# Will this change to a Trainium2 kernel pass its check?

The kernel runs 3 model parts in a row (unet, mamba780, pythia1b) on the 8 cores of one Trainium2 chip. It is written with Tile and Bass and kept as a source tree under src/, which a build step joins into one file. The check builds it, runs it in the instruction-level simulator with the race detector on, and compares the outputs with a reference. The source before the change passes.

## The change

~~~diff
--- a/src/common/arena.py
+++ b/src/common/arena.py
@@ -1,7 +1,7 @@
 from contextlib import contextmanager
 from src.common.kernel import BF, F32, P
 BASE, END = 16512, 229344
-SIZES = dict(CONST=8192, UW=33280, UG=23040, UA=19968, MO=9216, PK=49152, MA=27648, MW=28928, YT=7680, SPARE=5600)
+SIZES = dict(CONST=8192, UW=33280, UG=23040, UA=19968, MO=9216, PK=49152, MA=27648, MW=29568, YT=7680, SPARE=4960)
 START, _at = {}, BASE
 for _name, _size in SIZES.items():
     START[_name] = _at
--- /dev/null
+++ b/src/common/warm.py
@@ -0,0 +1,4 @@
+def warm(k, n, bank):
+    for _ in range(n):
+        k.pe.matmul(bank[:], k.sb["eye_bf"][:], k.sb["warm"][:])
+
--- a/src/mamba/config.py
+++ b/src/mamba/config.py
@@ -6,7 +6,7 @@
 CHUNKS = 10
 EXTRA = 4
 FOLD = ((0, 10, 128), (1, 11, 96), (8, 12, 16), (9, 13, 16))
-Z, U, BC, DT, WIDTH = 0, 384, 768, 1024, 1030
+Z, U, BC, DT, DT_END, WIDTH = 0, 384, 768, 1024, 1030, 1056
 EPS = 1e-5
 MASK = -(2.0**100)
 EIGHT = ("core_a", "core_b", "hbm")
--- a/src/mamba/prep.py
+++ b/src/mamba/prep.py
@@ -2,7 +2,7 @@
 from src.common.consts import repeat_table, second_table
 from src.common.kernel import ALU, BF
 from src.common.stream import RING, TURN, ring
-from src.mamba.config import FOLD, MASK
+from src.mamba.config import DT_END, FOLD, MASK
 from src.mamba.plan import L_BC, L_BCX, L_DT, L_DTX, L_U, L_UX, L_Z, L_ZX, vectors
 NVEC = 13
 def columns_begin(k):
@@ -56,11 +56,12 @@
     for i in (L_Z, L_ZX, L_U, L_UX, L_BC, L_BCX, L_DT, L_DTX):
         v.wait_ge(ring(k, i), TURN * (i // RING + 1))
     for ch in range(10):
-        v.tensor_scalar(s["win"][:, ch], s["win"][:, ch], s["gcol"][:, ch : ch + 1], None, ALU.mult).then_inc(k.sem("mp.w"), 1)
+        w = s["win"][:, ch, 0:DT_END]
+        v.tensor_scalar(w, w, s["gcol"][:, ch : ch + 1], None, ALU.mult).then_inc(k.sem("mp.w"), 1)
 def repeats(k):
     s, v = k.sb, k.dve
     v.wait_ge(k.sem("mp.w"), 10)
     for ch, x, rows in FOLD:
-        w = s["win"][0:rows, ch]
-        v.scalar_tensor_tensor(w, s["win"][0:rows, x], s["gcol"][0:rows, x : x + 1], w, ALU.mult, ALU.add).then_inc(k.sem("mp.w"), 1)
+        w = s["win"][0:rows, ch, 0:DT_END]
+        v.scalar_tensor_tensor(w, s["win"][0:rows, x, 0:DT_END], s["gcol"][0:rows, x : x + 1], w, ALU.mult, ALU.add).then_inc(k.sem("mp.w"), 1)
 
--- a/src/mamba/proj.py
+++ b/src/mamba/proj.py
@@ -1,5 +1,5 @@
 from src.common.exchange import arrival
-from src.mamba.config import CHUNKS, DT, MINE, WIDTH, Z
+from src.mamba.config import CHUNKS, DT, DT_END, MINE, Z
 from src.mamba.norm import GATHER
 def begin(k):
     for piece, value in (("A", 48), ("F", 96), ("B", 48)):
@@ -10,7 +10,7 @@
     s, pe = k.sb, k.pe
     for i in range(3):
         for ch in range(CHUNKS):
-            mm = pe.matmul(bank[:, 6 * i : 6 * i + 6], s["yT"][:, ch, 128 * i : 128 * i + 128], s["win"][:, ch, DT:WIDTH], start=(ch == 0), stop=(ch == 9))
+            mm = pe.matmul(bank[:, 6 * i : 6 * i + 6], s["yT"][:, ch, 128 * i : 128 * i + 128], s["win"][:, ch, DT:DT_END], start=(ch == 0), stop=(ch == 9))
     mm.then_inc(k.sem("mj.pe"), 1)
 def channels(k, bank, first):
     for ch in range(CHUNKS):
--- a/src/pythia/plan.py
+++ b/src/pythia/plan.py
@@ -8,7 +8,7 @@
 PLAN += pack("MA", 0, [("kp", (P, TOK, HEAD), BF)])
 PLAN += pack("UW", 0, [("wup", (P, CHUNKS, 128 * UP), BF)])
 PLAN += [("wdown", (P, UP, 2048), BF, "MW", 0), ("pwo", (P, 2, 2048), BF, "MW", 32768)]
-PLAN += pack("SPARE", 4352, [("prow", (NROWS, 128), BF), ("pcol", (P, NROWS), F32), ("rot", (64, 64), BF)])
+PLAN += pack("SPARE", 3712, [("prow", (NROWS, 128), BF), ("pcol", (P, NROWS), F32), ("rot", (64, 64), BF)])
 PLAN += pack("UA", 2560, [("xrow", (TOK, 128 * OWN), BF)])
 PLAN += pack("UA", 6400, [
     ("xh", (TOK, 128 * OWN), BF), ("xT", (P, CHUNKS, TOK), BF), ("ha", (P, CHUNKS, TOK), BF), ("hm", (P, CHUNKS, TOK), BF), ("pgain", (P, 4, CHUNKS, TOK), BF),
--- a/src/schedule.py
+++ b/src/schedule.py
@@ -1,6 +1,7 @@
 from src.common import arena, stream
 from src.common.exchange import PIECES, arrival, on_rank0_wait, sends_done
 from src.common.kernel import BF
+from src.common.warm import warm
 from src.common.tables import EXP, GELU, SILU, load_table
 from src.mamba import conv as m_conv, decay, gate, norm, output as m_output, plan as mamba, prep, proj, ssd
 from src.pythia import attention as p_attention, ffn, norm as p_norm, output as p_output, plan as pythia, prep as p_prep, qkv as p_qkv
@@ -17,24 +18,25 @@
     load.vectors(k)
     k.act.wait_ge(arrival(k, 0, "B"), 16)
     prep.dmas(k)
+    warm(k, 12, k.ps[7])
     conv.convolve1(k)
     after_gather(k, 0)
-    stream.issue(k, unet.L_C2, weights[unet.L_C2 : unet.EARLY])
-    stream.issue(k, pythia.L_KP, pythia.early(k))
+    stream.issue(k, unet.L_C2, weights[unet.L_C2 : unet.L_KS])
     conv.block2(k)
     prep.columns(k, k.ps[7])
     prep.diagonals(k)
     after_gather(k, 1)
-    stream.issue(k, unet.L_KS, weights[unet.EARLY :])
-    inputs = mamba.loads(k)
-    stream.issue(k, mamba.L_Z, inputs[0:2])
+    stream.issue(k, unet.L_KS, weights[unet.L_KS :])
+    stream.issue(k, pythia.L_KP, pythia.early(k))
+    warm(k, 12, k.ps[0])
     conv.convolve2(k)
     conv.block3(k)
     p_prep.dmas(k)
     after_gather(k, 2)
-    stream.issue(k, mamba.L_U, inputs[2:])
+    stream.issue(k, mamba.L_Z, mamba.loads(k))
     stream.issue(k, mamba.L_O, mamba.output_loads(k))
     stream.issue(k, pythia.L_K, pythia.resident(k, "k"))
+    warm(k, 14, k.ps[7])
     attention.run(k)
     conv.send(k, 3, "gB", 256)
     prep.gains(k)
@@ -42,66 +44,61 @@
     k.pe.wait_ge(k.sem("un.h"), 8)
     p_prep.columns(k, k.ps[5])
     p_prep.keys(k, (k.ps[0], k.ps[1]))
-    after_gather(k, 3)
-    stream.issue(k, pythia.L_Q, pythia.resident(k, "q"))
     output.project(k)
+    warm(k, 16, k.ps[7])
 def mamba_layer(k, y0):
     b = k.ps
     after_gather(k, 4)
-    stream.issue(k, pythia.L_V, pythia.resident(k, "vp"))
+    stream.issue(k, pythia.L_Q, pythia.resident(k, "qvp"))
     stream.issue(k, pythia.L_UP0, pythia.up(k, 0))
     stream.issue(k, pythia.L_UP1, pythia.up(k, 1))
     k.pe.wait_ge(k.sem("pk.ac"), 6)
     output.turn_rows(k)
     norm.squares(k)
     proj.begin(k)
-    got = output.send_rows(k, y0)
     proj.dt(k, b[0])
+    norm.sums(k, b[7])
     proj.channels(k, b[3], 384)
-    norm.sums(k, b[7])
-    for x in range(2):
-        proj.channels(k, b[1 + x], 768 + 128 * x)
+    proj.channels(k, b[1], 768)
+    decay.steps(k, b[0])
+    decay.cumulate(k, b[0])
+    decay.fades(k, 0, b[7])
+    proj.channels(k, b[2], 896)
+    decay.fades(k, 1, b[0])
     norm.spread(k, b[6])
-    decay.steps(k, b[0])
     m_conv.pad(k)
-    m_conv.scale(k, 2)
-    decay.cumulate(k, b[0])
-    for x in range(2):
+    for x in (2, 0, 1):
         m_conv.scale(k, x)
-    for m in (1, 2):
-        proj.channels(k, b[3 + m], 384 + 128 * m)
-    decay.fades(k, 0, b[7])
+    proj.channels(k, b[4], 512)
+    decay.fades(k, 2, b[7])
+    proj.channels(k, b[5], 640)
+    decay.fades(k, 3, b[0])
+    for x in (3, 4):
+        m_conv.scale(k, x)
+    m_conv.taps(k, 0)
+    decay.fades(k, 4, b[7])
+    m_conv.taps(k, 1)
     proj.gate(k, b[6], 2, "mn.dv", 2)
     gate.copy_z(k, 2, b[6])
-    for x in (3, 4):
-        m_conv.scale(k, x)
-    decay.fades(k, 1, b[0])
-    m_conv.taps(k, 0)
-    m_conv.taps(k, 1)
-    proj.gate(k, b[6], 1, "mg.z", 1)
-    decay.fades(k, 2, b[7])
-    gate.copy_z(k, 1, b[6])
-    m_conv.taps(k, 2)
-    decay.fades(k, 3, b[0])
-    proj.gate(k, b[6], 0, "mg.z", 2)
-    gate.copy_z(k, 0, b[6])
-    decay.fades(k, 4, b[7])
-    m_conv.taps(k, 3)
-    m_conv.taps(k, 4)
+    got = output.send_rows(k, y0)
+    for x in (2, 3, 4):
+        m_conv.taps(k, x)
     load_table(k, SILU)
     for x in range(5):
         m_conv.activate(k, x)
+    ssd.link(k, b[7])
+    proj.gate(k, b[6], 1, "mg.z", 1)
+    gate.copy_z(k, 1, b[6])
+    ssd.turn(k)
+    ssd.values(k)
     k.pe.wait_ge(k.sem("mf.ac"), 16)
     m_output.residual24(k, b[0])
-    k.pe.wait_ge(k.sem("mg.z"), 3)
-    m_output.residual(k, b[6])
+    proj.gate(k, b[6], 0, "mg.z", 2)
+    gate.copy_z(k, 0, b[6])
+    m_output.residual(k, b[3])
     k.sp.wait_ge(k.sem("mo.xp"), 1)
     k.sp.wait_ge(k.sem("mj.pe"), 9)
-    weights = pythia.last(k)
-    stream.issue(k, pythia.L_PO, weights[0:2])
-    ssd.link(k, b[7])
-    ssd.turn(k)
-    ssd.values(k)
+    stream.issue(k, pythia.L_PO, pythia.last(k)[0:2])
     gate.silu(k, 2)
     ssd.states(k, b[7], b[0])
     for c in (1, 0):
--- a/src/unet/load.py
+++ b/src/unet/load.py
@@ -34,6 +34,7 @@
     v.memset(s["ones_bf"][:], 1.0)
     v.memset(s["inv64"][:], 1.0 / 64)
     v.memset(s["neghalf"][:], -0.5)
+    v.memset(s["warm"][:], 0.0)
     v.memset(s["vec"][:, ZERO, :], 0.0)
     for g in ("gA", "gB"):
         v.memset(s[g][:, :, COL - 1 : COL], 0.0)
--- a/src/unet/plan.py
+++ b/src/unet/plan.py
@@ -48,12 +48,13 @@
     ("rec0", (P, 512), F32, "UA", 14944),
     ("rec1", (P, 128), F32, "UA", 16992),
     ("inv64", (P, 128), BF, "CONST", 3072),
+    ("warm", (P, 512), BF, "MA", 26496),
     ("neghalf", (P, 128), F32, "CONST", 3456),
     ("pt", (P, 2, 4, 512), BF, "UG", 0),
     ("ptc", (P, 4, 512), BF, "MA", 12288),
     ("yT", (P, CHUNKS, 384), BF, "YT", 0),
 ]
-L_C1, L_C2, L_Q, L_QS, L_K, EARLY, L_KS, L_V, L_VS, L_O = 0, 3, 6, 7, 8, 9, 10, 11, 12, 13
+L_C1, L_C2, L_Q, L_QS, L_K, L_KS, L_V, L_VS, L_O, EARLY = 0, 3, 6, 7, 8, 9, 10, 11, 12, 13
 LOADS = 14
 def _rows(dst, src):
     by = src.rearrange("(r q) n -> r q n", q=160)
~~~

## Review

The diff reorders src/schedule.py most heavily: stream issues, decay.fades calls, proj.gate calls, ssd.link and m_output.residual all move. What stands before and after those moved calls in the first part of the unchanged file, and which banks do they use?

~~~text
$ cat -n src/schedule.py | sed -n '8,87p'
8	def after_gather(k, n):
9	    k.sp.wait_ge(arrival(k, n, "B"), 16 * (n // 2 + 1))
10	def unet_layer(k):
11	    load.dmas(k)
12	    weights = unet.loads(k)
13	    stream.issue(k, 0, weights[0 : unet.L_C2])
14	    load.turn(k)
15	    prep.columns_begin(k)
16	    conv.block1(k)
17	    load.vectors(k)
18	    k.act.wait_ge(arrival(k, 0, "B"), 16)
19	    prep.dmas(k)
20	    conv.convolve1(k)
21	    after_gather(k, 0)
22	    stream.issue(k, unet.L_C2, weights[unet.L_C2 : unet.EARLY])
23	    stream.issue(k, pythia.L_KP, pythia.early(k))
24	    conv.block2(k)
25	    prep.columns(k, k.ps[7])
26	    prep.diagonals(k)
27	    after_gather(k, 1)
28	    stream.issue(k, unet.L_KS, weights[unet.EARLY :])
29	    inputs = mamba.loads(k)
30	    stream.issue(k, mamba.L_Z, inputs[0:2])
31	    conv.convolve2(k)
32	    conv.block3(k)
33	    p_prep.dmas(k)
34	    after_gather(k, 2)
35	    stream.issue(k, mamba.L_U, inputs[2:])
36	    stream.issue(k, mamba.L_O, mamba.output_loads(k))
37	    stream.issue(k, pythia.L_K, pythia.resident(k, "k"))
38	    attention.run(k)
39	    conv.send(k, 3, "gB", 256)
40	    prep.gains(k)
41	    prep.repeats(k)
42	    k.pe.wait_ge(k.sem("un.h"), 8)
43	    p_prep.columns(k, k.ps[5])
44	    p_prep.keys(k, (k.ps[0], k.ps[1]))
45	    after_gather(k, 3)
46	    stream.issue(k, pythia.L_Q, pythia.resident(k, "q"))
47	    output.project(k)
48	def mamba_layer(k, y0):
49	    b = k.ps
50	    after_gather(k, 4)
51	    stream.issue(k, pythia.L_V, pythia.resident(k, "vp"))
52	    stream.issue(k, pythia.L_UP0, pythia.up(k, 0))
53	    stream.issue(k, pythia.L_UP1, pythia.up(k, 1))
54	    k.pe.wait_ge(k.sem("pk.ac"), 6)
55	    output.turn_rows(k)
56	    norm.squares(k)
57	    proj.begin(k)
58	    got = output.send_rows(k, y0)
59	    proj.dt(k, b[0])
60	    proj.channels(k, b[3], 384)
61	    norm.sums(k, b[7])
62	    for x in range(2):
63	        proj.channels(k, b[1 + x], 768 + 128 * x)
64	    norm.spread(k, b[6])
65	    decay.steps(k, b[0])
66	    m_conv.pad(k)
67	    m_conv.scale(k, 2)
68	    decay.cumulate(k, b[0])
69	    for x in range(2):
70	        m_conv.scale(k, x)
71	    for m in (1, 2):
72	        proj.channels(k, b[3 + m], 384 + 128 * m)
73	    decay.fades(k, 0, b[7])
74	    proj.gate(k, b[6], 2, "mn.dv", 2)
75	    gate.copy_z(k, 2, b[6])
76	    for x in (3, 4):
77	        m_conv.scale(k, x)
78	    decay.fades(k, 1, b[0])
79	    m_conv.taps(k, 0)
80	    m_conv.taps(k, 1)
81	    proj.gate(k, b[6], 1, "mg.z", 1)
82	    decay.fades(k, 2, b[7])
83	    gate.copy_z(k, 1, b[6])
84	    m_conv.taps(k, 2)
85	    decay.fades(k, 3, b[0])
86	    proj.gate(k, b[6], 0, "mg.z", 2)
87	    gate.copy_z(k, 0, b[6])
~~~

Lines 48 to 87 showed the old order: three proj.gate calls into b[6], fades alternating b[7] and b[0], and send_rows ahead of proj.dt. The remaining part was not shown. What follows m_output.residual and ssd.states in src/schedule.py, and which banks and waits come next?

~~~text
$ cat -n src/schedule.py | sed -n '87,150p'
87	    gate.copy_z(k, 0, b[6])
88	    decay.fades(k, 4, b[7])
89	    m_conv.taps(k, 3)
90	    m_conv.taps(k, 4)
91	    load_table(k, SILU)
92	    for x in range(5):
93	        m_conv.activate(k, x)
94	    k.pe.wait_ge(k.sem("mf.ac"), 16)
95	    m_output.residual24(k, b[0])
96	    k.pe.wait_ge(k.sem("mg.z"), 3)
97	    m_output.residual(k, b[6])
98	    k.sp.wait_ge(k.sem("mo.xp"), 1)
99	    k.sp.wait_ge(k.sem("mj.pe"), 9)
100	    weights = pythia.last(k)
101	    stream.issue(k, pythia.L_PO, weights[0:2])
102	    ssd.link(k, b[7])
103	    ssd.turn(k)
104	    ssd.values(k)
105	    gate.silu(k, 2)
106	    ssd.states(k, b[7], b[0])
107	    for c in (1, 0):
108	        gate.silu(k, c)
109	    ssd.inside(k, 2, b[4])
110	    ssd.carried(k, 2, b[7])
111	    gate.gate(k, 2, b[4])
112	    ssd.inside(k, 1, b[5])
113	    ssd.carried_pe(k, 1, b[0])
114	    ssd.inside(k, 0, b[3])
115	    gate.turn(k, 2, b[6])
116	    ssd.carried_dve(k, 1, b[0])
117	    on_rank0_wait(k, "un.rows", got)
118	    gate.send24(k)
119	    for c, bank, out in ((1, b[5], b[1]), (0, b[3], b[2])):
120	        gate.gate(k, c, bank)
121	        gate.turn(k, c, out)
122	    k.pe.wait_ge(k.sem("mg.out"), 1)
123	    m_output.last24(k, b[4])
124	    p_prep.gains(k)
125	    k.sp.wait_ge(k.sem("un.own"), 16)
126	    m_output.hand_over(k)
127	def pythia_layer(k, y1):
128	    b = k.ps
129	    load_table(k, EXP)
130	    k.pool.wait_ge(k.sem("mo.r"), 32)
131	    gate.send(k)
132	    k.sp.wait_ge(k.sem("mg.r"), 32)
133	    stream.issue(k, pythia.L_DN1, pythia.last(k)[2:])
134	    p_output.begin(k)
135	    p_norm.statistics(k)
136	    p_norm.turn(k, "xh", b[3], "pn.dv", 7)
137	    p_norm.affine(k, 0, "ha", b[3])
138	    p_norm.affine(k, 1, "hm", b[3])
139	    for i, bank in enumerate((b[1], b[2], b[6])):
140	        p_qkv.project(k, i, bank)
141	    p_qkv.finish(k, (b[1], b[2], b[6]), b[0])
142	    p_attention.scores(k, b[4], b[5])
143	    p_attention.softmax(k, b[5])
144	    ffn.up(k, b[7], range(0, 4))
145	    p_attention.turn(k, b[0], b[3])
146	    p_attention.mix(k, b[1])
147	    ffn.up(k, b[7], range(4, 8))
148	    load_table(k, GELU)
149	    ffn.gelu(k, b[7])
150	    p_norm.turn(k, "xrow", b[4], "mo.r", 32)
~~~

Lines 109 to 121 show b[4], b[5] and b[3] reused by ssd.inside, and the diff moves m_output.residual from b[6] to b[3], without the mg.z wait of line 96. Which instructions does src/mamba/output.py emit in residual and residual24, and which semaphores guard the bank?

~~~text
$ cat -n src/mamba/output.py | sed -n '1,60p'
1	from src.common.exchange import to_rank0
2	from src.common.kernel import ALU, AXIS, BF
3	from src.common.stream import RING, TURN, ring
4	from src.mamba.config import EPS, INNER, OUT, OUT_A, OUT_B
5	from src.mamba.plan import L_O
6	PICK = (0, 1, 8, 9)
7	def residual(k, bank):
8	    s, pe = k.sb, k.pe
9	    for c in range(3):
10	        for i, ch in enumerate(PICK):
11	            mm = pe.matmul(bank[:, OUT_B * c : OUT_B * c + OUT_B], s["yT"][:, ch, 128 * c : 128 * c + 128], s["sel"][:, i], start=(i == 0), stop=(i == 3))
12	    mm.then_inc(k.sem("mo.xp"), 1)
13	    k.dve.wait_ge(k.sem("mo.xp"), 1)
14	    k.dve.tensor_copy(s["xb"][:].rearrange("p c n -> p (c n)"), bank[:, 0 : 3 * OUT_B]).then_inc(k.sem("mo.x"), 1)
15	def residual24(k, bank):
16	    s, pe, b, eye = k.sb, k.pe, bank[:].bitcast(BF), k.sb["eye_bf"]
17	    pe.transpose(b[0:24, 0:128], s["x0"][:, 360:384], eye[:])
18	    pe.transpose(b[0:24, 128:160], s["x1"][64:96, 104:128], eye[64:96, 64:96])
19	    for i, ch in enumerate(PICK):
20	        mm = pe.matmul(bank[0:24, 128 : 128 + OUT_B], s["yT"][:, ch, 360:384], s["sel"][:, i], start=(i == 0), stop=(i == 3))
21	    mm.then_inc(k.sem("mo.pe24"), 1)
22	    v = k.dve
23	    v.wait_ge(k.sem("mo.pe24"), 1)
24	    v.tensor_copy(s["x24"][:, 0:OUT_A], b[0:24, 0:OUT_A])
25	    v.tensor_copy(s["x24"][:, OUT_A:OUT], bank[0:24, 128 : 128 + OUT_B]).then_inc(k.sem("mo.dv24"), 1)
26	def scale(k, out, sums, dv, value, pool):
27	    v = k.dve
28	    v.tensor_reduce(out, sums, AXIS.X, ALU.add).then_inc(dv, 1)
29	    v.wait_ge(dv, value - 1)
30	    v.tensor_scalar(out, out, 1.0 / INNER, EPS, ALU.mult, ALU.add).then_inc(dv, 1)
31	    k.pool.wait_ge(dv, value)
32	    k.pool.tensor_tensor(out, out, k.sb["neghalf"][0 : out.shape[0], 0:1], ALU.pow).then_inc(pool, 1)
33	def last24(k, bank):
34	    s, pe, v = k.sb, k.pe, k.dve
35	    pe.wait_ge(ring(k, L_O), TURN * (L_O // RING + 1))
36	    pe.wait_ge(k.sem("mg.r24"), 32)
37	    for kk in range(24):
38	        mm = pe.matmul(bank[0:24, 0:OUT], s["G24"][:, kk], s["wom"][:, kk], start=(kk == 0), stop=(kk == 23))
39	    mm.then_inc(k.sem("mo.pe24"), 1)
40	    v.wait_ge(k.sem("mg.r24"), 32)
41	    scale(k, s["rs24"][:], s["ssg24"][:], k.sem("mo.dv24"), 3, k.sem("mo.pool24"))
42	    v.wait_ge(k.sem("mo.pool24"), 1)
43	    v.wait_ge(k.sem("mo.pe24"), 2)
44	    v.scalar_tensor_tensor(s["y24"][:], bank[0:24, 0:OUT], s["rs24"][:], s["x24"][:], ALU.mult, ALU.add).then_inc(k.sem("mo.dv24"), 1)
45	def hand_over(k):
46	    p, x, y = k.pool, k.sb["xrow"], k.sb["y24"]
47	    p.wait_ge(k.sem("mo.dv24"), 4)
48	    how = dict(remote_sem=k.sem("mo.r"), local_sem=k.sem("mg.l"), repeat="R p c -> S p (R c)")
49	    p.remote_dma_broadcast_einops(x[:, 0 : 8 * OUT_A], y[:, 0:OUT_A], **how)
50	    p.remote_dma_broadcast_einops(x[:, 8 * OUT_A :], y[:, OUT_A:OUT], **how)
51	def block_scale(k, c):
52	    k.dve.wait_ge(k.sem("mg.r"), 32)
53	    scale(k, k.sb["rs"][:, c : c + 1], k.sb["ssg"][:, :, c], k.sem("mo.dv"), 6 - 2 * c, k.sem("mo.pool"))
54	def project(k, c, bank):
55	    s, pe = k.sb, k.pe
56	    pe.wait_ge(k.sem("mg.r"), 32)
57	    for kk in range(24):
58	        mm = pe.matmul(bank[:, 0:OUT], s["G"][:, kk, 128 * c : 128 * c + 128], s["wom"][:, kk], start=(kk == 0), stop=(kk == 23))
59	    mm.then_inc(k.sem("mo.pe"), 1)
60	def evacuate(k, c, bank):
~~~

The diff also moves ssd.link, ssd.turn and ssd.values of src/mamba/ssd.py ahead of the two residuals, so their position against b[3], b[7] and the counts they wait for changes. Which banks, semaphores and counts do link, turn, values, states and inside use?

~~~text
$ cat -n src/mamba/ssd.py | sed -n '1,78p'
1	from src.common.kernel import ALU, BF
2	from src.mamba.config import HEAD, HEADS, MINE
3	def heads(ap):
4	    return ap.rearrange("p (h e) -> p h e", h=HEADS)
5	def over(col, c, n):
6	    return col[:, HEADS * c : HEADS * c + HEADS].unsqueeze(2).to_broadcast([128, HEADS, n])
7	def link(k, bank):
8	    s, pe, a, v = k.sb, k.pe, k.act, k.dve
9	    pe.wait_ge(k.sem("mc.ac"), 2)
10	    for c in range(3):
11	        t = slice(128 * c, 128 * c + 128)
12	        mm = pe.matmul(bank[:, t], s["putT"][:, t], s["getT"][:, t])
13	    mm.then_inc(k.sem("ms.pe"), 1)
14	    a.wait_ge(k.sem("ms.pe"), 1)
15	    a.copy(s["link"][:], bank[:, 0:384]).then_inc(k.sem("ms.ac"), 1)
16	    v.wait_ge(k.sem("ms.ac"), 1)
17	    for c in range(3):
18	        v.wait_ge(k.sem("mf.ac"), 6 * c + 6)
19	        e = s["E"][:, 6 * c : 6 * c + 6]
20	        v.tensor_tensor(e, e, s["link"][:, 128 * c : 128 * c + 128].unsqueeze(1).to_broadcast([128, HEADS, 128]), ALU.mult).then_inc(k.sem("ms.dv"), 1)
21	def turn(k):
22	    s, pe, sp = k.sb, k.pe, k.sem("ms.pe")
23	    b4, b5, eye = k.ps[4][:].bitcast(BF), k.ps[5][:].bitcast(BF), s["eye_bf"]
24	    pe.wait_ge(k.sem("mc.ac"), 5)
25	    for c in range(3):
26	        for m in range(3):
27	            dst = (b4[:, 512 * c : 512 * c + 384] if c < 2 else b5[:, 0:384])[:, 128 * m : 128 * m + 128]
28	            mm = pe.transpose(dst, s["valT"][:, m, 128 * c : 128 * c + 128], eye[:])
29	        if c == 1:
30	            mm.then_inc(sp, 1)
31	    for c in range(2):
32	        mm = pe.transpose(b5[:, 512 + 128 * c : 640 + 128 * c], s["putT"][:, 128 * c : 128 * c + 128], eye[:])
33	    mm.then_inc(sp, 1)
34	def values(k):
35	    s, v, a, sp, dv = k.sb, k.dve, k.act, k.sem("ms.pe"), k.sem("ms.dv")
36	    b4, b5 = k.ps[4][:].bitcast(BF), k.ps[5][:].bitcast(BF)
37	    a.wait_ge(sp, 3)
38	    a.copy(s["put2"][:].rearrange("p c n -> p (c n)"), b5[:, 512:768]).then_inc(k.sem("ms.ac"), 1)
39	    v.wait_ge(sp, 2)
40	    for c in range(2):
41	        v.tensor_tensor(heads(s["vald"][:, c]), heads(b4[:, 512 * c : 512 * c + 384]), over(s["dt"], c, HEAD), ALU.mult).then_inc(dv, 1)
42	    v.wait_ge(k.sem("md.ac"), 7)
43	    for c in range(2):
44	        v.wait_ge(dv, 4 + c)
45	        v.tensor_tensor(heads(s["vald2"][:, c]), heads(s["vald"][:, c]), over(s["de"], c, HEAD), ALU.mult).then_inc(dv, 1)
46	    v.wait_ge(k.sem("ms.ac"), 2)
47	    v.tensor_tensor(heads(s["vald"][:, 2]), heads(b5[:, 0:384]), over(s["dt"], 2, HEAD), ALU.mult).then_inc(dv, 1)
48	def states(k, bank1, bank2):
49	    s, pe, v, sp, dv = k.sb, k.pe, k.dve, k.sem("ms.pe"), k.sem("ms.dv")
50	    pe.wait_ge(dv, 7)
51	    pe.wait_ge(k.sem("ms.ac"), 2)
52	    for c, bank in enumerate((bank1, bank2)):
53	        pe.matmul(bank[:, 0:MINE], s["put2"][:, c], s["vald2"][:, c]).then_inc(sp, 1)
54	    v.wait_ge(sp, 4)
55	    v.tensor_copy(s["S1"][:], bank1[:, 0:MINE]).then_inc(dv, 1)
56	    v.tensor_tensor(heads(s["Rb"][:]), heads(bank1[:, 0:MINE]), over(s["et"], 1, HEAD), ALU.mult).then_inc(dv, 1)
57	    v.wait_ge(sp, 5)
58	    v.wait_ge(dv, 10)
59	    v.tensor_tensor(s["S2"][:], s["Rb"][:], bank2[:, 0:MINE], ALU.add).then_inc(dv, 1)
60	def inside(k, c, bank):
61	    s, pe = k.sb, k.pe
62	    pe.wait_ge(k.sem("ms.dv"), 8)
63	    for m in range(3):
64	        pe.matmul(bank[:, 128 * m : 128 * m + 128], s["valT"][:, m, 128 * c : 128 * c + 128], s["dskip"][:, m], start=(m == 0), stop=False, skip_group_check=True)
65	    for h in range(HEADS):
66	        mm = pe.matmul(bank[:, HEAD * h : HEAD * h + HEAD], s["E"][:, 6 * c + h], s["vald"][:, c, HEAD * h : HEAD * h + HEAD],
67	                       start=False, stop=(h == HEADS - 1), skip_group_check=True)
68	    mm.then_inc(k.sem("ms.pe"), 1)
69	def carried_pe(k, c, bank):
70	    k.pe.wait_ge(k.sem("ms.dv"), 11)
71	    k.pe.matmul(bank[:, 0:MINE], k.sb["getT"][:, 128 * c : 128 * c + 128], k.sb["S2" if c == 2 else "S1"][:]).then_inc(k.sem("ms.pe"), 1)
72	def carried_dve(k, c, bank):
73	    k.dve.wait_ge(k.sem("ms.pe"), 11 - 2 * c)
74	    k.dve.tensor_tensor(heads(k.sb["ysum"][:, c - 1]), heads(bank[:, 0:MINE]), over(k.sb["er"], c, HEAD), ALU.mult).then_inc(k.sem("ms.dv"), 1)
75	def carried(k, c, bank):
76	    carried_pe(k, c, bank)
77	    carried_dve(k, c, bank)
~~~

residual24 reads b[0] on DVE after mo.pe24, and states writes b[0] behind ms.dv 7, which values now raises before residual24. Open: that b[0] order, warm bytes at MA 26496, ps[7] and ps[0] around warm, ring order. Where are "MA", "SPARE", "MW" and ring names placed?

~~~text
$ grep -rnE '"MA"|"SPARE"|"MW"|sem\("m[gd]\.z"\)|"warm"|def (issue|ring|loads|early|copy_z|gate|fades|resident)\(|^RING|^TURN|^L_|k\.ps\[[07]\]' src
src/mamba/proj.py:19:def gate(k, bank, i, sem, value):
src/mamba/decay.py:42:def fades(k, g, bank):
src/mamba/gate.py:3:def copy_z(k, c, bank):
src/mamba/gate.py:6:    k.act.activation(k.sb["sz"][:, c], bank[:, 0:MINE], ACT.Identity, scale=k.sb["rst"][:, c : c + 1]).then_inc(k.sem("mg.z"), 1)
src/mamba/gate.py:8:    k.act.wait_ge(k.sem("mg.z"), 3 - c)
src/mamba/gate.py:10:def gate(k, c, bank):
src/mamba/plan.py:8:PLAN += pack("MW", 0, [("win", (P, KC, WIDTH), BF)])
src/mamba/plan.py:19:PLAN += pack("MA", 0, [("sq", (P, CHUNKS, 384), BF)])
src/mamba/plan.py:20:PLAN += pack("MA", 0, [("sz", (P, 3, MINE), BF), ("mg", (P, 3, MINE), BF), ("gT", (P, 3, 384), BF), ("sqj", (P, MINE), BF)])
src/mamba/plan.py:21:PLAN += pack("MA", 7680, [("Rb", (P, 384), F32), ("uS", (P, 5, 392), BF), ("valT", (P, 3, 384), BF), ("putT", (P, 384), BF), ("getT", (P, 384), BF)])
src/mamba/plan.py:22:PLAN += pack("MA", 16992, [
src/mamba/plan.py:29:L_Z, L_ZX, L_U, L_UX, L_BC, L_BCX, L_DT, L_DTX, L_O = range(FIRST, FIRST + 9)
src/mamba/plan.py:37:def loads(k):
src/pythia/plan.py:8:PLAN += pack("MA", 0, [("kp", (P, TOK, HEAD), BF)])
src/pythia/plan.py:10:PLAN += [("wdown", (P, UP, 2048), BF, "MW", 0), ("pwo", (P, 2, 2048), BF, "MW", 32768)]
src/pythia/plan.py:11:PLAN += pack("SPARE", 4352, [("prow", (NROWS, 128), BF), ("pcol", (P, NROWS), F32), ("rot", (64, 64), BF)])
src/pythia/plan.py:18:PLAN += pack("MA", 7680, [("rv", (P, 8, 2 * TOK), F32), ("y2row", (TOK, 2048), BF), ("po", (P, CHUNKS, TOK), F32), ("ysl", (P, 2, TOK), F32),
src/pythia/plan.py:20:L_KP = EARLY
src/pythia/plan.py:21:L_K, L_Q, L_V, L_VP, L_UP0, L_UP1, L_PO, L_DN0, L_DN1 = range(MAMBA_LOADS, MAMBA_LOADS + 9)
src/pythia/plan.py:26:def early(k):
src/pythia/plan.py:29:def resident(k, names):
src/schedule.py:25:    prep.columns(k, k.ps[7])
src/schedule.py:44:    p_prep.keys(k, (k.ps[0], k.ps[1]))
src/schedule.py:96:    k.pe.wait_ge(k.sem("mg.z"), 3)
src/common/stream.py:1:RING = 8
src/common/stream.py:2:TURN = 48
src/common/stream.py:3:def ring(k, i):
src/common/stream.py:5:def issue(k, first, loads):
src/unet/output.py:33:    bank, eye = k.ps[0][:].bitcast(BF), s["eye_bf"]
src/unet/plan.py:53:    ("ptc", (P, 4, 512), BF, "MA", 12288),
src/unet/plan.py:56:L_C1, L_C2, L_Q, L_QS, L_K, EARLY, L_KS, L_V, L_VS, L_O = 0, 3, 6, 7, 8, 9, 10, 11, 12, 13
src/unet/plan.py:61:def loads(k):
src/unet/conv.py:44:    wide, fold = k.ps[0][:].bitcast(BF)[:, 0:512], k.ps[1][:].bitcast(BF)[:, 0:128]
src/unet/attention.py:5:RING = ((6, 7), (0, 1))
src/unet/attention.py:6:TURNED = ((2, 3), (4, 5))
src/unet/attention.py:97:    rec, mixed, sums, h = (("rec0", k.ps[0][:], k.ps[1][:], "h0"), ("rec1", k.ps[6][:, 0:128], k.ps[7][:, 0:128], "h1"))[i]
src/unet/attention.py:124:    minus_max(k, k.ps[0], ((0, 0, range(4)), (64, 1, range(4))), 8)
src/unet/attention.py:126:    k.act.copy(k.sb["mrow"][:], k.ps[0][:]).then_inc(k.sem("un.ex"), 1)
src/unet/load.py:45:    wide, fold, cols, eye = k.ps[0][:].bitcast(BF), k.ps[1][:].bitcast(BF), k.ps[2][:].bitcast(BF), s["eye_bf"]
src/unet/qkv.py:10:    pe, w, g, bank = k.pe, k.sb["wq"], k.sb["gA"], k.ps[0]
(41 lines in all)
~~~

The search showed copy_z running on ACT in src/mamba/gate.py line 6, placed the tiles and loads at the quoted plan lines, and left bank order open. If mg.z comes from ACT alone, proj.gate may not order b[0]. Which engines and semaphores do copy_z and silu use?

~~~text
$ cat -n src/mamba/gate.py | sed -n '1,45p'
1	from src.common.kernel import ACT, ALU, BF
2	from src.mamba.config import MINE
3	def copy_z(k, c, bank):
4	    k.act.wait_ge(k.sem("mj.pe"), 9 - c)
5	    k.act.wait_ge(k.sem("mn.pool"), 1)
6	    k.act.activation(k.sb["sz"][:, c], bank[:, 0:MINE], ACT.Identity, scale=k.sb["rst"][:, c : c + 1]).then_inc(k.sem("mg.z"), 1)
7	def silu(k, c):
8	    k.act.wait_ge(k.sem("mg.z"), 3 - c)
9	    k.act.activation(k.sb["sz"][:, c], k.sb["sz"][:, c], ACT.Silu).then_inc(k.sem("mg.ac"), 1)
10	def gate(k, c, bank):
11	    s, v, a = k.sb, k.dve, k.act
12	    v.wait_ge(k.sem("ms.pe"), 10 - 2 * c)
13	    v.wait_ge(k.sem("mg.ac"), 3 - c)
14	    y = bank[:, 0:MINE]
15	    if c:
16	        v.wait_ge(k.sem("ms.dv"), 14 - c)
17	        v.tensor_tensor(s["ysum"][:, c - 1], y, s["ysum"][:, c - 1], ALU.add).then_inc(k.sem("mg.dv"), 1)
18	        v.wait_ge(k.sem("mg.dv"), 3 - c)
19	        y = s["ysum"][:, c - 1]
20	    v.tensor_tensor(s["mg"][:, c], y, s["sz"][:, c], ALU.mult).then_inc(k.sem("mg.out"), 1)
21	    a.wait_ge(k.sem("mg.out"), 3 - c)
22	    if c < 2:
23	        a.wait_ge(k.sem("mg.sq"), 2 - c)
24	    a.activation(s["sqj"][:], s["mg"][:, c], ACT.Square, accum_out=s["ssq"][:, c : c + 1]).then_inc(k.sem("mg.sq"), 1)
25	def turn(k, c, bank):
26	    s, pe, v, n = k.sb, k.pe, k.dve, 3 - c
27	    b = bank[:].bitcast(BF)
28	    pe.wait_ge(k.sem("mg.out"), n)
29	    for m in range(3):
30	        mm = pe.transpose(b[:, 128 * m : 128 * m + 128], s["mg"][:, c, 128 * m : 128 * m + 128], s["eye_bf"][:])
31	    mm.then_inc(k.sem("mg.pe"), 1)
32	    v.wait_ge(k.sem("mg.pe"), n)
33	    src = b[:, 0:384].rearrange("p (m t) -> p m t", m=3)
34	    gain = s["gcol"][:, 14:17].unsqueeze(2)
35	    if c == 2:
36	        v.tensor_tensor(s["gT24"][:], src[:, :, 104:128], gain.to_broadcast([128, 3, 24]), ALU.mult).then_inc(k.sem("mg.t"), 1)
37	    v.tensor_tensor(s["gT"][:, :, 128 * c : 128 * c + 128], src, gain.to_broadcast([128, 3, 128]), ALU.mult).then_inc(k.sem("mg.t"), 1)
38	def send24(k):
39	    s, p = k.sb, k.pool
40	    how = dict(remote_sem=k.sem("mg.r24"), local_sem=k.sem("mg.l"))
41	    p.wait_ge(k.sem("mg.sq"), 1)
42	    p.remote_dma_broadcast_einops(s["ssg24"][:].unsqueeze(2), s["ssq"][104:128, 2:3], repeat="R p i -> S p R i", **how)
43	    p.wait_ge(k.sem("mg.t"), 1)
44	    dst = s["G24"][:].rearrange("p (r m) t -> p r (m t)", r=8)
45	    p.remote_dma_broadcast_einops(dst, s["gT24"][:].rearrange("p m t -> p (m t)"), repeat="R p f -> S p R f", **how)
~~~

The search also pointed to gate at line 19 of src/mamba/proj.py, and the diff calls it for block 0 between residual24 and residual. Which waits does the PE take in begin, dt, channels and gate, and does any of them wait for a DVE count raised after residual24?

~~~text
$ cat -n src/mamba/proj.py | sed -n '1,40p'
1	from src.common.exchange import arrival
2	from src.mamba.config import CHUNKS, DT, MINE, WIDTH, Z
3	from src.mamba.norm import GATHER
4	def begin(k):
5	    for piece, value in (("A", 48), ("F", 96), ("B", 48)):
6	        k.pe.wait_ge(arrival(k, GATHER, piece), value)
7	    k.pe.wait_ge(k.sem("mp.w"), 14)
8	    k.pe.wait_ge(k.sem("un.y"), 4)
9	def dt(k, bank):
10	    s, pe = k.sb, k.pe
11	    for i in range(3):
12	        for ch in range(CHUNKS):
13	            mm = pe.matmul(bank[:, 6 * i : 6 * i + 6], s["yT"][:, ch, 128 * i : 128 * i + 128], s["win"][:, ch, DT:WIDTH], start=(ch == 0), stop=(ch == 9))
14	    mm.then_inc(k.sem("mj.pe"), 1)
15	def channels(k, bank, first):
16	    for ch in range(CHUNKS):
17	        mm = k.pe.matmul(bank[:, 0:384], k.sb["win"][:, ch, first : first + 128], k.sb["yT"][:, ch], start=(ch == 0), stop=(ch == 9))
18	    mm.then_inc(k.sem("mj.pe"), 1)
19	def gate(k, bank, i, sem, value):
20	    k.pe.wait_ge(k.sem(sem), value)
21	    for ch in range(CHUNKS):
22	        mm = k.pe.matmul(bank[:, 0:384], k.sb["yT"][:, ch, 128 * i : 128 * i + 128], k.sb["win"][:, ch, Z : Z + MINE], start=(ch == 0), stop=(ch == 9))
23	    mm.then_inc(k.sem("mj.pe"), 1)
~~~

The search pointed to fades at line 42 of src/mamba/decay.py, whose calls on b[0] and b[7] the diff interleaves with proj.channels. Which engine reads each bank in fades, which count lets the PE overwrite it, and how does mf.ac grow to the 16 of schedule line 94?

~~~text
$ cat -n src/mamba/decay.py | sed -n '1,70p'
1	from src.common.kernel import ACT, ALU
2	def blocks(ap):
3	    return ap.rearrange("p (c h) -> p c h", c=3)
4	def steps(k, bank):
5	    s, v, a, dv, ac = k.sb, k.dve, k.act, k.sem("md.dv"), k.sem("md.ac")
6	    a.wait_ge(k.sem("mp.dv"), 5)
7	    a.activation(s["na"][:], s["b18"][:, 6:12], ACT.Exp).then_inc(ac, 1)
8	    v.wait_ge(k.sem("mj.pe"), 1)
9	    v.wait_ge(k.sem("mn.pool"), 1)
10	    v.tensor_tensor(blocks(s["dx"][:]), blocks(bank[:, 0:18]), s["rst"][:].unsqueeze(2).to_broadcast([128, 3, 6]), ALU.mult).then_inc(dv, 1)
11	    v.wait_ge(dv, 1)
12	    v.tensor_tensor(blocks(s["dx"][:]), blocks(s["dx"][:]), s["b18"][:, 0:6].unsqueeze(1).to_broadcast([128, 3, 6]), ALU.add).then_inc(dv, 1)
13	    a.wait_ge(dv, 2)
14	    a.activation(s["dl"][:], s["dx"][:], ACT.Abs).then_inc(ac, 1)
15	    a.wait_ge(ac, 2)
16	    a.activation(s["dl"][:], s["dl"][:], ACT.Exp, scale=-1.0).then_inc(ac, 1)
17	    a.wait_ge(ac, 3)
18	    a.activation(s["dl"][:], s["dl"][:], ACT.Ln, bias=1.0).then_inc(ac, 1)
19	    v.wait_ge(ac, 4)
20	    v.scalar_tensor_tensor(s["dt"][:], s["dx"][:], 0.0, s["dl"][:], ALU.max, ALU.add).then_inc(dv, 1)
21	    v.wait_ge(dv, 3)
22	    na = s["na"][:].unsqueeze(1).to_broadcast([128, 3, 6])
23	    v.scalar_tensor_tensor(blocks(s["da"][:]), blocks(s["dt"][:]), -1.0, na, ALU.mult, ALU.mult).then_inc(dv, 1)
24	    v.wait_ge(dv, 4)
25	    v.tensor_copy(s["dah"][:], s["da"][:]).then_inc(dv, 1)
26	    v.wait_ge(dv, 5)
27	    v.tensor_tensor(s["dal"][:], s["da"][:], s["dah"][:], ALU.subtract).then_inc(dv, 1)
28	def cumulate(k, bank):
29	    s, pe, v, a, dv, ac = k.sb, k.pe, k.dve, k.act, k.sem("md.dv"), k.sem("md.ac")
30	    pe.wait_ge(dv, 4)
31	    pe.matmul(bank[:, 0:18], s["tri"][:], s["da"][:])
32	    pe.matmul(bank[:, 18:36], s["ones_f"][:], s["da"][:]).then_inc(k.sem("md.pe"), 1)
33	    v.wait_ge(k.sem("md.pe"), 1)
34	    v.tensor_scalar(s["nrl"][:], bank[:, 0:18], -1.0, None, ALU.mult).then_inc(dv, 1)
35	    v.tensor_copy(s["tot"][:], bank[:, 18:36]).then_inc(dv, 1)
36	    v.wait_ge(dv, 8)
37	    v.tensor_tensor(s["de"][:], s["tot"][:], s["nrl"][:], ALU.add).then_inc(dv, 1)
38	    a.wait_ge(dv, 9)
39	    a.activation(s["er"][:], s["nrl"][:], ACT.Exp, scale=-1.0).then_inc(ac, 1)
40	    a.activation(s["de"][:], s["de"][:], ACT.Exp).then_inc(ac, 1)
41	    a.activation(s["et"][:], s["tot"][:], ACT.Exp).then_inc(ac, 1)
42	def fades(k, g, bank):
43	    s, pe, a, fp, fa = k.sb, k.pe, k.act, k.sem("mf.pe"), k.sem("mf.ac")
44	    n = 4 if g < 4 else 2
45	    if g == 0:
46	        pe.wait_ge(k.sem("md.dv"), 9)
47	    elif g >= 2:
48	        pe.wait_ge(fa, 4 * (g - 1))
49	    pe.matmul(bank[:, 0 : 128 * n], s["eye_bf"][:], s["mask4"][:, 0 : 128 * n], start=True, stop=False)
50	    for i in range(n):
51	        q = 4 * g + i
52	        for term in ("dah", "dal"):
53	            mm = pe.matmul(bank[:, 128 * i : 128 * i + 128], s[term][:, q : q + 1].to_broadcast([128, 128]), s["tri_bf"][:], start=False,
54	                           stop=(i == n - 1 and term == "dal"))
55	    mm.then_inc(fp, 1)
56	    a.wait_ge(fp, g + 1)
57	    for i in range(n):
58	        q = 4 * g + i
59	        a.activation(s["E"][:, q], bank[:, 128 * i : 128 * i + 128], ACT.Exp, bias=s["nrl"][:, q : q + 1]).then_inc(fa, 1)
~~~

gate.py lines 4 to 9 put copy_z and silu on ACT; proj.py line 20 waits mg.z, and decay.py lines 42 to 59 read banks on ACT: no DVE count after residual24. Still open: x0, x1, warm bytes. Which Mamba tiles lie where, over what bytes?

~~~text
$ cat -n src/mamba/plan.py | sed -n '1,64p'
1	from concourse import bass
2	from src.common.arena import pack
3	from src.common.kernel import BF, F32, P
4	from src.mamba.config import BC, CHUNKS, DT, EXTRA, MINE, OUT, OUT_A, OUT_B, U, WIDTH, Z
5	from src.unet.plan import LOADS as UNET_LOADS
6	KC = CHUNKS + EXTRA
7	PLAN = pack("CONST", 4096, [("tri", (P, 128), F32), ("ones_f", (P, 128), F32), ("mask4", (P, 512), BF), ("mask_f", (P, 512), F32)])
8	PLAN += pack("MW", 0, [("win", (P, KC, WIDTH), BF)])
9	PLAN += pack("CONST", 1632, [("tri_bf", (P, 128), BF), ("dah", (P, 18), BF), ("dal", (P, 18), BF), ("gT24", (P, 3, 24), BF)])
10	PLAN += pack("MO", 0, [("wom", (P, 24, OUT), BF)])
11	PLAN += pack("UG", 0, [("G", (P, 24, 384), BF)])
12	PLAN += pack("UA", 6400, [
13	    ("E", (P, 18, 128), BF), ("vald", (P, 3, MINE), BF), ("vald2", (P, 2, MINE), BF), ("S1", (P, MINE), BF), ("S2", (P, MINE), BF),
14	    ("ysum", (P, 2, MINE), F32)])
15	PLAN += pack("UA", 19456, [("wcol", (P, 10), BF), ("sel", (P, 4, OUT_B), BF)])
16	PLAN += pack("UG", 18432, [
17	    ("link", (P, 384), BF), ("put2", (P, 2, 128), BF), ("y1a", (P, 3, OUT_A), BF), ("y1b", (P, 3, OUT_B), BF), ("xb", (P, 3, OUT_B), BF),
18	    ("G24", (P, 24, 24), BF), ("ssg24", (24, 8), F32), ("y24", (24, OUT), BF), ("x24", (24, OUT), BF)])
19	PLAN += pack("MA", 0, [("sq", (P, CHUNKS, 384), BF)])
20	PLAN += pack("MA", 0, [("sz", (P, 3, MINE), BF), ("mg", (P, 3, MINE), BF), ("gT", (P, 3, 384), BF), ("sqj", (P, MINE), BF)])
21	PLAN += pack("MA", 7680, [("Rb", (P, 384), F32), ("uS", (P, 5, 392), BF), ("valT", (P, 3, 384), BF), ("putT", (P, 384), BF), ("getT", (P, 384), BF)])
22	PLAN += pack("MA", 16992, [
23	    ("dg", (P, 20, 128), BF), ("dskip", (P, 3, 128), BF), ("mvrow", (17, 128), BF), ("trow", (4, 640), BF), ("brow3", (1, 18), BF),
24	    ("gcol", (P, 17), F32), ("tapc", (P, 20), F32), ("b18", (P, 18), F32), ("skc", (P, 3), F32), ("rst", (P, 3), F32),
25	    ("dx", (P, 18), F32), ("dl", (P, 18), F32), ("dt", (P, 18), F32), ("da", (P, 18), F32), ("na", (P, 6), F32), ("nrl", (P, 18), F32),
26	    ("tot", (P, 18), F32), ("er", (P, 18), F32), ("de", (P, 18), F32), ("et", (P, 18), F32), ("ssq", (P, 3), F32),
27	    ("ssg", (P, 8, 3), F32), ("rs", (P, 3), F32), ("rs24", (24, 1), F32), ("selx", (P, 4, OUT_B), F32)])
28	FIRST = UNET_LOADS
29	L_Z, L_ZX, L_U, L_UX, L_BC, L_BCX, L_DT, L_DTX, L_O = range(FIRST, FIRST + 9)
30	LOADS = FIRST + 9
31	def _rows(dst, src):
32	    by = src.rearrange("(r q) n -> r q n", q=160)
33	    return [(dst[:, 0:8], src.rearrange("(r q) n -> q r n", q=160)[0:128])] + [(dst[:, 8 + h], by[:, 128 + h : 160 : 2]) for h in range(2)]
34	def _extra(dst, src):
35	    last = src[1408:1440].rearrange("(c h) n -> c h n", h=2)
36	    return [(dst[:, 10], src[1280:1408]), (dst[0:96, 11], src[1440:1536]), (dst[0:16, 12:14], last)]
37	def loads(k):
38	    win, w = k.sb["win"], {x: k.ins[f"mamba780_w_{x}"] for x in ("z", "u", "dt")}
39	    mine = w["u"][:, bass.ds(k.rank(k.sp) * MINE, MINE)]
40	    out = []
41	    for at, n, src in ((Z, MINE, w["z"]), (U, MINE, mine), (BC, 256, w["u"][:, 3072:3328]), (DT, 6, w["dt"])):
42	        out += [_rows(win[:, :, at : at + n], src[0:1280]), _extra(win[:, :, at : at + n], src)]
43	    return out
44	def output_loads(k):
45	    w, rank = k.sb["wom"], k.rank(k.sp)
46	    by = k.ins["mamba780_w_o"].rearrange("(k p) n -> p k n", p=128)
47	    a, b = by[:, :, bass.ds(rank * OUT_A, OUT_A)], by[:, :, bass.ds(rank * OUT_B + 1280, OUT_B)]
48	    return [[(w[:, 0:12, 0:OUT_A], a[:, 0:12]), (w[:, 12:24, 0:OUT_A], a[:, 12:24]), (w[:, :, OUT_A:OUT], b)]]
49	def vectors(k):
50	    s, ins = k.sb, {x: k.ins[f"mamba780_{x}"] for x in ("g_a", "taps", "dt_bias", "a_log", "skip", "g_o")}
51	    g, r = ins["g_a"], s["mvrow"]
52	    by = g[0:1280].rearrange("(r q) -> r q", q=160)
53	    out = [(r[0:8, :], by[:, 0:128], False)]
54	    out += [(r[8 + h : 9 + h, :].rearrange("o (r c) -> o r c", r=8), by[:, 128 + h : 160 : 2].unsqueeze(0), True) for h in range(2)]
55	    out += [(r[10:11, :], g[1280:1408].unsqueeze(0), False), (r[11:12, 0:96], g[1440:1536].unsqueeze(0), False)]
56	    out += [(r[12 + h : 13 + h, 0:16], g[1408 + h : 1440 : 2].unsqueeze(0), True) for h in range(2)]
57	    out += [(r[14:17, :], ins["g_o"].rearrange("(m p) -> m p", p=128), False)]
58	    mine = ins["taps"][:, bass.ds(k.rank(k.act) * MINE, MINE)]
59	    out += [(s["trow"][:, 0:384], mine, False), (s["trow"][:, 384:640], ins["taps"][:, 3072:3328], False)]
60	    return out + [(s["brow3"][:, 6 * i : 6 * i + 6], ins[x].unsqueeze(0), False) for i, x in enumerate(("dt_bias", "a_log", "skip"))]
~~~

src/unet/plan.py holds the warm tile of the diff, the load numbers and likely x0 and x1 that residual24 transposes; the Mamba plan alone cannot show whether put2 or vald lies on them. Where are x0, x1 and the h tiles placed, and in what order do the loads stand?

~~~text
$ cat -n src/unet/plan.py | sed -n '8,82p'
8	    ("eye_bf", (P, 128), BF, "CONST", 2560),
9	    ("ones_bf", (P, 128), BF, "CONST", 2816),
10	    ("wc1", (P, CHUNKS, 3, MINE), BF, "UW", 0),
11	    ("wc2", (P, CHUNKS, 3, MINE), BF, "UW", 9600),
12	    ("wq", (P, CHUNKS, 192), BF, "UW", 19200),
13	    ("wk", (P, CHUNKS, 192), BF, "UW", 23040),
14	    ("wv", (P, CHUNKS, MINE), BF, "UW", 26880),
15	    ("wo", (P, CHUNKS, MINE), BF, "UW", 30080),
16	    ("gA", (P, CHUNKS, PITCH), BF, "UG", 0),
17	    ("gB", (P, CHUNKS, PITCH), BF, "UG", 11520),
18	    ("xt", (P, 4, MINE), BF, "UA", 0),
19	    ("x0", (P, 512), BF, "UA", 1280),
20	    ("x1", (P, 128), BF, "UA", 2304),
21	    ("xn0", (P, 512), F32, "UA", 2560),
22	    ("xn1", (P, 128), F32, "UA", 4608),
23	    ("h0", (P, 512), BF, "UA", 5120),
24	    ("h1", (P, 128), BF, "UA", 6144),
25	    ("vrow", (16, MINE), BF, "UA", 6400),
26	    ("vrow4", (16, 128), BF, "UA", 6720),
27	    ("vec", (P, 11, 2), F32, "UA", 6976),
28	    ("gn_st", (P, 12), F32, "UA", 7072),
29	    ("gn_mv", (P, 4), F32, "UA", 7136),
30	    ("gn_gm", (P, 4), F32, "UA", 7168),
31	    ("gn_hi", (P, 4), BF, "CONST", 1536),
32	    ("gn_lo", (P, 4), BF, "CONST", 1568),
33	    ("gn_ms", (P, 2), F32, "CONST", 1600),
34	    ("gn_sc", (P, 2), F32, "UA", 7200),
35	    ("gn_bi", (P, 2), F32, "UA", 7232),
36	    ("brow", (4, 128), BF, "UA", 7264),
37	    ("brv", (1, MINE), BF, "UA", 7520),
38	    ("bcol", (P, 4), F32, "UA", 7840),
39	    ("bvb", (P, MINE), F32, "UA", 7872),
40	    ("q0", (P, 512), BF, "UA", 8512),
41	    ("k0", (P, 512), BF, "UA", 9536),
42	    ("qs", (P, 256), BF, "UA", 10560),
43	    ("ks", (P, 512), BF, "UA", 11072),
44	    ("v0", (P, 4, MINE), BF, "UA", 12096),
45	    ("negm", (P, 3, 4), BF, "UA", 13376),
46	    ("mrow", (P, 512), BF, "UA", 13408),
47	    ("mrowc", (P, 256), BF, "UA", 14432),
48	    ("rec0", (P, 512), F32, "UA", 14944),
49	    ("rec1", (P, 128), F32, "UA", 16992),
50	    ("inv64", (P, 128), BF, "CONST", 3072),
51	    ("neghalf", (P, 128), F32, "CONST", 3456),
52	    ("pt", (P, 2, 4, 512), BF, "UG", 0),
53	    ("ptc", (P, 4, 512), BF, "MA", 12288),
54	    ("yT", (P, CHUNKS, 384), BF, "YT", 0),
55	]
56	L_C1, L_C2, L_Q, L_QS, L_K, EARLY, L_KS, L_V, L_VS, L_O = 0, 3, 6, 7, 8, 9, 10, 11, 12, 13
57	LOADS = 14
58	def _rows(dst, src):
59	    by = src.rearrange("(r q) n -> r q n", q=160)
60	    return [(dst[:, 0:8], src.rearrange("(r q) n -> q r n", q=160)[0:128])] + [(dst[:, 8 + h], by[:, 128 + h : 160 : 2]) for h in range(2)]
61	def loads(k):
62	    s, w = k.sb, {x: k.ins[f"unet_w_{x}"] for x in ("c1", "c2", "q", "k", "v", "o")}
63	    odd = k.rank(k.sp) % 2
64	    out = [_rows(s[f"w{c}"][:, :, j], w[c][j]) for c in ("c1", "c2") for j in range(3)]
65	    for x in "qk":
66	        out.append(_rows(s[f"w{x}"][:, :, 0:128], w[x][:, bass.ds(odd * 192, 128)]))
67	        out.append(_rows(s[f"w{x}"][:, :, 128:192], w[x][:, 128:192]))
68	    out.append(_rows(s["wv"][:, :, 0:128], w["v"][:, bass.ds(odd * 192, 128)]))
69	    out.append(_rows(s["wv"][:, :, 128:160], w["v"][:, bass.ds(odd * 32 + 128, 32)]))
70	    by = w["o"].rearrange("(k q) n -> q k n", q=320)
71	    last = w["o"].rearrange("(k q) n -> k q n", q=320)[:, 128:192].rearrange("k (x h) n -> k x (h n)", h=2)
72	    wo = s["wo"]
73	    out.append([(wo[:, 0:8:2], by[0:128]), (wo[:, 1:8:2], by[192:320]), (wo[:, 8:10].rearrange("p h n -> p (h n)"), last)])
74	    assert len(out) == LOADS - 1
75	    return out
~~~

The plans showed x0 and x1 below UA 2560, E from UA 6400, put2 in UG, so values does not overwrite x0 or x1. Still open: does any line of src/ make the PE wait for mo.dv24 or mo.x before states?

~~~text
$ grep -rnE 'mo\.(dv24|x"|xp|pe24)|un\.(rows|own)|ms\.dv|ms\.ac|def (send_rows|project|turn_rows)|memset\(s\["warm|b\[0\]' src
src/mamba/output.py:12:    mm.then_inc(k.sem("mo.xp"), 1)
src/mamba/output.py:13:    k.dve.wait_ge(k.sem("mo.xp"), 1)
src/mamba/output.py:14:    k.dve.tensor_copy(s["xb"][:].rearrange("p c n -> p (c n)"), bank[:, 0 : 3 * OUT_B]).then_inc(k.sem("mo.x"), 1)
src/mamba/output.py:21:    mm.then_inc(k.sem("mo.pe24"), 1)
src/mamba/output.py:23:    v.wait_ge(k.sem("mo.pe24"), 1)
src/mamba/output.py:25:    v.tensor_copy(s["x24"][:, OUT_A:OUT], bank[0:24, 128 : 128 + OUT_B]).then_inc(k.sem("mo.dv24"), 1)
src/mamba/output.py:39:    mm.then_inc(k.sem("mo.pe24"), 1)
src/mamba/output.py:41:    scale(k, s["rs24"][:], s["ssg24"][:], k.sem("mo.dv24"), 3, k.sem("mo.pool24"))
src/mamba/output.py:43:    v.wait_ge(k.sem("mo.pe24"), 2)
src/mamba/output.py:44:    v.scalar_tensor_tensor(s["y24"][:], bank[0:24, 0:OUT], s["rs24"][:], s["x24"][:], ALU.mult, ALU.add).then_inc(k.sem("mo.dv24"), 1)
src/mamba/output.py:47:    p.wait_ge(k.sem("mo.dv24"), 4)
src/mamba/output.py:54:def project(k, c, bank):
src/mamba/output.py:63:    v.wait_ge(k.sem("mo.x"), 1)
src/mamba/gate.py:16:        v.wait_ge(k.sem("ms.dv"), 14 - c)
src/mamba/ssd.py:15:    a.copy(s["link"][:], bank[:, 0:384]).then_inc(k.sem("ms.ac"), 1)
src/mamba/ssd.py:16:    v.wait_ge(k.sem("ms.ac"), 1)
src/mamba/ssd.py:20:        v.tensor_tensor(e, e, s["link"][:, 128 * c : 128 * c + 128].unsqueeze(1).to_broadcast([128, HEADS, 128]), ALU.mult).then_inc(k.sem("ms.dv"), 1)
src/mamba/ssd.py:35:    s, v, a, sp, dv = k.sb, k.dve, k.act, k.sem("ms.pe"), k.sem("ms.dv")
src/mamba/ssd.py:38:    a.copy(s["put2"][:].rearrange("p c n -> p (c n)"), b5[:, 512:768]).then_inc(k.sem("ms.ac"), 1)
src/mamba/ssd.py:46:    v.wait_ge(k.sem("ms.ac"), 2)
src/mamba/ssd.py:49:    s, pe, v, sp, dv = k.sb, k.pe, k.dve, k.sem("ms.pe"), k.sem("ms.dv")
src/mamba/ssd.py:51:    pe.wait_ge(k.sem("ms.ac"), 2)
src/mamba/ssd.py:62:    pe.wait_ge(k.sem("ms.dv"), 8)
src/mamba/ssd.py:70:    k.pe.wait_ge(k.sem("ms.dv"), 11)
src/mamba/ssd.py:74:    k.dve.tensor_tensor(heads(k.sb["ysum"][:, c - 1]), heads(bank[:, 0:MINE]), over(k.sb["er"], c, HEAD), ALU.mult).then_inc(k.sem("ms.dv"), 1)
src/pythia/qkv.py:6:def project(k, i, bank):
src/schedule.py:59:    proj.dt(k, b[0])
src/schedule.py:65:    decay.steps(k, b[0])
src/schedule.py:68:    decay.cumulate(k, b[0])
src/schedule.py:78:    decay.fades(k, 1, b[0])
src/schedule.py:85:    decay.fades(k, 3, b[0])
src/schedule.py:95:    m_output.residual24(k, b[0])
src/schedule.py:98:    k.sp.wait_ge(k.sem("mo.xp"), 1)
src/schedule.py:106:    ssd.states(k, b[7], b[0])
src/schedule.py:113:    ssd.carried_pe(k, 1, b[0])
src/schedule.py:116:    ssd.carried_dve(k, 1, b[0])
src/schedule.py:117:    on_rank0_wait(k, "un.rows", got)
src/schedule.py:125:    k.sp.wait_ge(k.sem("un.own"), 16)
src/schedule.py:141:    p_qkv.finish(k, (b[1], b[2], b[6]), b[0])
src/schedule.py:145:    p_attention.turn(k, b[0], b[3])
(46 lines in all)
~~~

src/unet/output.py was named with ps[0] at line 33, and the diff delays send_rows and puts a warm call on ps[7] after output.project. Which engines and waits do project, turn_rows and send_rows use, and could the late send_rows block a queue or the PE?

~~~text
$ cat -n src/unet/output.py | sed -n '1,70p'
1	from src.common.exchange import arrival, gather160, to_rank0
2	from src.common.kernel import ALU, BF
3	from src.common.stream import RING, TURN, ring
4	from src.unet.config import BO, CHUNKS, COL, MINE
5	from src.unet.plan import L_O
6	def project(k):
7	    pe, v, s, o, y, g, vec = k.pe, k.dve, k.sb, k.sem("un.o"), k.sem("un.y"), k.sb["gB"], k.sb["vec"]
8	    def part(chunks, a, b, first, last):
9	        for ch in chunks:
10	            mm = pe.matmul(k.ps[2][:, a:b], s["wo"][:, ch, 0:128], g[:, ch, COL + a : COL + b], start=(first and ch == 0), stop=(last and ch == 7), skip_group_check=True)
11	        return mm
12	    pe.wait_ge(ring(k, L_O), TURN * (L_O // RING + 1))
13	    pe.wait_ge(arrival(k, 3, "A"), 32)
14	    part(range(8), 0, 256, True, False)
15	    pe.wait_ge(arrival(k, 3, "F"), 64)
16	    part((8, 9), 0, 512, False, False)
17	    pe.wait_ge(arrival(k, 3, "B"), 32)
18	    part(range(8), 256, 512, False, True).then_inc(o, 1)
19	    for ch in range(CHUNKS):
20	        for j in range(4):
21	            at = COL + 128 * j
22	            mm = pe.matmul(k.ps[3][32 * j : 32 * j + 32, 0:128], s["wo"][:, ch, 128:160], g[:, ch, at : at + 128],
23	                           start=(ch == 0), stop=(ch == 9), tile_position=(0, 32 * j))
24	    mm.then_inc(o, 1)
25	    v.wait_ge(o, 1)
26	    v.scalar_tensor_tensor(s["x0"][:], k.ps[2][:], vec[:, BO, 0:1], s["xn0"][:], ALU.add, ALU.add).then_inc(y, 1)
27	    v.wait_ge(o, 2)
28	    v.scalar_tensor_tensor(s["x1"][:], k.ps[3][:, 0:128], vec[:, BO, 1:2], s["xn1"][:], ALU.add, ALU.add).then_inc(y, 1)
29	    k.pool.wait_ge(y, 2)
30	    gather160(k, 4, s["yT"], 0, s["x0"][:, 0:384], s["x1"], 256)
31	def turn_rows(k):
32	    pe, v, s, o, y = k.pe, k.dve, k.sb, k.sem("un.o"), k.sem("un.y")
33	    bank, eye = k.ps[0][:].bitcast(BF), s["eye_bf"]
34	    pe.wait_ge(y, 2)
35	    for i in range(4):
36	        pe.transpose(bank[:, 128 * i : 128 * i + 128], s["x0"][:, 128 * i : 128 * i + 128], eye[:])
37	    pe.transpose(bank[:, 512:640], s["x1"][:], eye[:]).then_inc(o, 1)
38	    v.wait_ge(o, 3)
39	    v.tensor_copy(s["xt"][:, :, 0:128], bank[:, 0:512].rearrange("p (i c) -> p i c", i=4)).then_inc(y, 1)
40	    v.tensor_copy(s["xt"][:, :, 128:160], bank[:, 512:640].rearrange("p (j c) -> p j c", j=4)).then_inc(y, 1)
41	def send_rows(k, dram):
42	    y, xt = k.sem("un.y"), k.sb["xt"][:]
43	    own = dram.rearrange("(i p) c -> p i c", p=128)
44	    k.sp.wait_ge(y, 4)
45	    k.sp.dma_start(out=own[:, :, 0:MINE], in_=xt).then_inc(k.sem("un.own"), 16)
46	    k.pool.wait_ge(y, 4)
47	    return to_rank0(k, lambda r: [(own[:, :, MINE * r : MINE * r + MINE], xt)], "un.rows")
~~~

The search found no PE wait for mo.dv24 or mo.x, but printed 40 of 46 hits, so that is not complete; output.py lines 44 to 47 put send_rows on SP and pool, so it does not block the PE. Warm bank readers and stream waits stay open. Does the race detector report b[0] between residual24 and states?

## Verdict

1. The change moves ssd.link, turn and values ahead of residual24, moves residual to b[3], and adds warm matmuls.
2. b[0] before: DVE ran residual24's copies (src/mamba/output.py 24-25) before the vald work in src/mamba/ssd.py 41-47. The PE wait for ms.dv 7 in ssd.states (line 50) therefore implied that b[0] had been read.
3. b[0] now: link raises ms.dv to 3, and values to 7 with vald2, all ahead of residual24 on DVE. states can meet ms.dv 7 and ms.ac 2 while DVE still reads b[0]; line 53 writes bank2[:, 0:MINE] over those rows.
4. Between them the PE has proj.gate, which waits for mg.z 2, raised on ACT by copy_z (src/mamba/gate.py 6), and residual, which has no PE wait. Neither orders the DVE read.
5. b[3]: inside(0) follows carried_pe's wait for ms.dv 11, raised in states after residual's DVE copy. Closed.
6. Bytes: warm begins at MA 26496, likely past selx; x0 and x1 end at UA 2560, below E at 6400. The new SPARE offset of the prow pack is consistent in the diff, as the pack begins where pwo ends: MW 32768 plus 8192 equals 29568 + 7680 + 3712.
7. Load numbers stay consecutive: L_KS is 9, EARLY is 13. Stream waits and the warm banks' earlier readers were not read and stay open.
8. The b[0] overlap weighs most: likely a data race.

Forecast: data race.

## The check

~~~text
tile_stack_unet_mamba780_pythia1b.py: 35 modules, 1701 lines
E   concourse.bass_interp.WorkerRaceCondition: Worker process crashed during simulation: 1 (exit code 1), 2 (exit code 1), 3 (exit code 1), 4 (exit code 1), 5 (exit code 1), 6 (exit code 1), 7 (exit code 1), 8 (exit code 1)
E   Worker 1 raised bass_rust.PsumBankConflict: PSUM bank conflict (core 0): DVE READ(bank0) and the earlier PE WRITE(bank0) both use PSUM bank 0, partitions 0-31, and nothing orders them: the earlier instruction is PE instruction #1011 and engine DVE is only synchronized with PE instructions through #987. Two engines may not access one 2048-byte PSUM bank within the same 32-partition quadrant at the same time, reads included and whether or not their bytes overlap (here partitions 0-127 on PE and 0-23 on DVE): the bank is one single-ported RAM per partition and the hardware does not arbitrate. On trn2 the NEFF runs to completion and NRT reports TRAINIUM_NC_ERROR_TYPE_PSUM_COLLISION (NRT_EXEC_COMPLETED_WITH_ERR, code 1004), a colliding read can return corrupted data and a colliding Activation or DVE write is mostly dropped; measured for every pairing of a PE write, an Activation read or write and a DVE read or write in one block, clean across quadrants and across banks. Order the two with a semaphore wait, or put them on different banks. (neuron-cc's scheduler fences such pairs, in a 
E   Prior Instruction I-2310 :  PE Matmult out=[dt.float32@bank0_set:[[512, 128], [1, 384]]] in=[dt.bfloat16@timed_kernel/vald2_158_set+384:[[768, 128], [1, 384]], dt.bfloat16@timed_kernel/put2_165_set+128:[[256, 128], [1, 128]]] start_tensor_calc=True stop_tensor_calc=True tile_size=(128, 128) tile_position=(0, 0)  update:S[ms_pe]++1 layer=timed_kernel
E   Current Instruction I-2265 : DVE TensorCopy wait:S[mo_pe24]>=1 out=[dt.bfloat16@timed_kernel/x24_172_set:[[192, 24], [1, 160]]] in=[dt.bfloat16@bank0_set:[[1024, 24], [1, 160]]]  layer=timed_kernel
E   Prior WRITE AP: PhysicalAccessPattern(ap=[[512, 128], [1, 384]], offset=0, dtype=dt.float32, dynamic_ap_info=None, memref='bank0', memsetref='bank0_set', shape_register=None, bass_ap=None)
E   Current READ AP: PhysicalAccessPattern(ap=[[1024, 24], [1, 160]], offset=0, dtype=dt.bfloat16, dynamic_ap_info=None, memref='bank0', memsetref='bank0_set', shape_register=None, bass_ap=None)
E   Prior Instruction Traceback:
E     File "test_sim_stack_unet_mamba780_pythia1b.py", line 1161, in test_tile_stack_unet_mamba780_pythia1b
E       _rtest()
E     File "test_sim_stack_unet_mamba780_pythia1b.py", line 867, in test_tile_stack_unet_mamba780_pythia1b
E       _ret = tile_stack_unet_mamba780_pythia1b_kernel(tc, ins, outs)
E     File "src/main.py:9, in tile_stack_unet_mamba780_pythia1b_kernel
E       schedule__run(common_kernel__Kernel(tc, ins, outs))
E     File "src/schedule.py:176, in schedule__run
E       schedule__mamba_layer(k, y0)
E     File "src/schedule.py:103, in schedule__mamba_layer
E       mamba_ssd__states(k, b[7], b[0])
E     File "src/mamba/ssd.py:53, in mamba_ssd__states
E       pe.matmul(bank[:, 0:mamba_config__MINE], s["put2"][:, c], s["vald2"][:, c]).then_inc(sp, 1)
E   Current Instruction Traceback:
E     File "test_sim_stack_unet_mamba780_pythia1b.py", line 1161, in test_tile_stack_unet_mamba780_pythia1b
E       _rtest()
E     File "test_sim_stack_unet_mamba780_pythia1b.py", line 867, in test_tile_stack_unet_mamba780_pythia1b
E       _ret = tile_stack_unet_mamba780_pythia1b_kernel(tc, ins, outs)
E     File "src/main.py:9, in tile_stack_unet_mamba780_pythia1b_kernel
E       schedule__run(common_kernel__Kernel(tc, ins, outs))
E     File "src/schedule.py:176, in schedule__run
E       schedule__mamba_layer(k, y0)
E     File "src/schedule.py:95, in schedule__mamba_layer
E       mamba_output__residual24(k, b[0])
E     File "src/mamba/output.py:24, in mamba_output__residual24
E       v.tensor_copy(s["x24"][:, 0:mamba_config__OUT_A], b[0:24, 0:mamba_config__OUT_A])
E   (The other workers' errors are in this exception's `raised`, and on stderr.)
1 failed
~~~

## Finding the cause

The message answered the question: PE write of b[0] at src/mamba/ssd.py 53 precedes the DVE read at src/mamba/output.py 24 unordered. The earlier search was cut at 40 of 46 hits. Which lines in the whole of src/ raise or wait for mo.dv24, and where does states stand?

~~~text
$ grep -rnE 'mo\.dv24|residual24|ssd\.(link|turn|values|states)|m_output\.residual|mo\.pe24' src
src/mamba/output.py:15:def residual24(k, bank):
src/mamba/output.py:21:    mm.then_inc(k.sem("mo.pe24"), 1)
src/mamba/output.py:23:    v.wait_ge(k.sem("mo.pe24"), 1)
src/mamba/output.py:25:    v.tensor_copy(s["x24"][:, OUT_A:OUT], bank[0:24, 128 : 128 + OUT_B]).then_inc(k.sem("mo.dv24"), 1)
src/mamba/output.py:39:    mm.then_inc(k.sem("mo.pe24"), 1)
src/mamba/output.py:41:    scale(k, s["rs24"][:], s["ssg24"][:], k.sem("mo.dv24"), 3, k.sem("mo.pool24"))
src/mamba/output.py:43:    v.wait_ge(k.sem("mo.pe24"), 2)
src/mamba/output.py:44:    v.scalar_tensor_tensor(s["y24"][:], bank[0:24, 0:OUT], s["rs24"][:], s["x24"][:], ALU.mult, ALU.add).then_inc(k.sem("mo.dv24"), 1)
src/mamba/output.py:47:    p.wait_ge(k.sem("mo.dv24"), 4)
src/schedule.py:89:    ssd.link(k, b[7])
src/schedule.py:92:    ssd.turn(k)
src/schedule.py:93:    ssd.values(k)
src/schedule.py:95:    m_output.residual24(k, b[0])
src/schedule.py:98:    m_output.residual(k, b[3])
src/schedule.py:103:    ssd.states(k, b[7], b[0])
~~~

The complete search showed mo.dv24 first raised by residual24's second copy, on DVE, and waited for by name in src/mamba/output.py line 47, by pool; scale gets it as an argument. src/schedule.py has residual24 at 95 and states at 103. Does one PE wait for mo.dv24 before states clear the reported conflict?

The message names PSUM bank 0: the PE matmul of ssd.states (src/mamba/ssd.py 53, called at src/schedule.py 103) writes it, and the DVE copy of residual24 (src/mamba/output.py 24, called at src/schedule.py 95) reads it, and nothing orders the two. The change put values (line 93) ahead of residual24. DVE therefore raises ms.dv to 3 in link and to 7 with vald2 before it reads b[0], and the PE wait for ms.dv 7 in states no longer implies that read. Before the change residual24's copies stood ahead of link and values on DVE, so the same wait covered them. The read ends with mo.dv24 at 1; the PE waits for it nowhere in the printed lines.

~~~diff
--- a/src/schedule.py
+++ b/src/schedule.py
@@ -100,6 +100,7 @@
     k.sp.wait_ge(k.sem("mj.pe"), 9)
     stream.issue(k, pythia.L_PO, pythia.last(k)[0:2])
     gate.silu(k, 2)
+    k.pe.wait_ge(k.sem("mo.dv24"), 1)
     ssd.states(k, b[7], b[0])
     for c in (1, 0):
         gate.silu(k, c)
~~~

The reported conflict on bank 0 should be gone, since both DVE copies finish before mo.dv24 reaches 1. No cycle is expected: residual24's matmuls stand earlier on the PE. The kernel likely passes, though later bank reuse is unproven.

~~~text
tile_stack_unet_mamba780_pythia1b.py: 35 modules, 1702 lines
Relative error of output 0 in the simulator: 2.764e-03
Relative error of output 1 in the simulator: 4.613e-03
Relative error of output 2 in the simulator: 5.408e-03
1 passed
~~~

## Why

In src/schedule.py the change puts ssd.link and ssd.values ahead of residual24. On DVE, link raises ms.dv to 3 and values to 7 with vald2, all before residual24's copies read b[0] (src/mamba/output.py 24-25). The PE wait for ms.dv 7 in ssd.states (src/mamba/ssd.py 50) thus leaves the matmul into b[0] at line 53 unordered with that read. The check reported PsumBankConflict on bank 0 between this matmul and the first copy. With one PE wait for mo.dv24 at 1 added before states, and the rest of the change kept, the check passed.

The b[0] write in states held where the PE waited for a count that DVE raised after residual24's read (ms.dv 7 before the change, mo.dv24 1 in the passing version), and failed where it waited for no such count.

Read before the verdict: src/schedule.py:8-87, src/schedule.py:87-150, src/mamba/output.py:1-60, src/mamba/ssd.py:1-78, src/mamba/gate.py:1-45, src/mamba/proj.py:1-40, src/mamba/decay.py:1-70, src/mamba/plan.py:1-64, src/unet/plan.py:8-82, src/unet/output.py:1-70.
